# Will this change to a Trainium2 kernel pass its check?

The kernel runs 3 model parts in a row (starcoder3, gmlpb, pe) on the 8 cores of one Trainium2 chip. It is written with Tile and Bass and kept as a source tree under src/, which a build step joins into one file. The check builds it, runs it in the instruction-level simulator with the race detector on, and compares the outputs with a reference. The source before the change passes.

## The change

~~~diff
--- a/src/common/arena.py
+++ b/src/common/arena.py
@@ -1,7 +1,7 @@
 SIZES = {
     "w_q": 9216, "w_kv": 12288, "w_dn": 36864, "x": 6144, "x_own": 3072, "xr": 3840, "bo": 768, "w_up": 36864, "h": 24576, "h4": 6144,
     "mix_": 6144, "h2_": 6144, "w_o": 18432, "q": 3840, "k": 1280, "kv_own": 512, "kv_all": 4096, "kv": 2048, "kv4": 512,
-    "part0": 5120, "recv": 8192, "hid_own": 7680, "res": 7680, "part1": 5120, "x2rows": 6144, "rt_raw": 640, "rt_wide": 1280, "b_dn": 768,
+    "part0": 5120, "recv": 8192, "hid_own": 7680, "res": 7680, "part1": 5120, "x2rows": 6144, "cos_raw": 640, "cos_wide": 1280, "sin_raw": 640, "sin_wide": 1280, "b_dn": 768,
     "g_in": 24576, "g_out": 12288, "side": 4096, "gx": 1024, "gh": 512, "gate": 3072, "raw": 1024, "gated": 3072, "gt": 1536,
     "g_s": 3072, "b_s": 3072, "b_out": 1024, "b_in": 1024, "xb": 2048, "gy": 2048, "pos_rows": 1024, "pos_turn": 1024, "pos": 512,
     "pos_s": 512, "b_pos": 32, "gst": 32,
@@ -20,17 +20,18 @@
 END = I + 6144
 PLACES = (
     stack(A, "w_q0", "w_q1", "w_kv") | stack(A, "w_dn")
-    | stack(B, "x0", "x1", "x2", "x3", "x_own", "rt_raw", "rt_wide") | stack(B, "w_up") | stack(B, "p_qkv", "p_fold", "p_o", "p_up", "hp")
+    | stack(B, "x0", "x1", "x2", "x3", "x_own", "cos_raw", "cos_wide", "sin_raw", "sin_wide") | stack(B, "w_up") | stack(B, "p_qkv", "p_fold", "p_o", "p_up", "hp")
     | stack(C, "h", "h4") | stack(C, "h2_0", "h2_1", "h2_2", "h2_3", "h2_4")
-    | stack(C, "gh", "gate", "raw0", "raw1", "raw2", "gt", "g_s0", "b_s0", "g_s1", "b_s1", "b_out0", "b_out1", "b_in0", "b_in1", "xb", "gy0", "pos0", "pos1", "pos_s")
+    | stack(C, "g_s0", "b_s0", "b_out0", "b_in0", "pos0", "gh", "pos_s", "gt", "pos1") | stack(C + 12288, "gate", "raw0", "raw1", "raw2", "xb", "gy0", "g_s1", "b_s1", "b_out1", "b_in1")
     | stack(C, "px", "ph_own", "pqk", "pv", "p_mix", "p_xb", "p_xn", "p_h2own", "p_y", "p_ls_a", "p_b_o", "p_ls_m", "p_b_down", "p_hid")
     | stack(D, "mix_0", "mix_1", "mix_2", "mix_3", "mix_4", "w_o") | stack(D, "g_in", "g_out", "side0", "side1", "side2")
     | stack(D, "p_h2", "p_recv") | stack(D + 24576, "p_dn") | stack(D + 36864, "p_x2", "p_xd")
     | stack(F, "q", "k", "kv_own", "kv_all", "kv", "kv4") | stack(F, "part0", "recv", "p_m") | stack(G, "xr", "bo")
     | stack(G, "hid_own") | stack(H, "res") | stack(H, "part1", "gst0", "gst1", "b_pos0", "b_pos1", "pos_rows0") | stack(I, "x2rows")
 )
-SAME = {"x4": "mix_4", "gated": "gate", "pos_rows1": "pos_rows0", "pos_turn": "gt", "gx": "gt", "gy1": "gy0", "p_part": "p_qkv",
-        "mixg0": "raw0", "mixg1": "raw1", "p_low": "p_xb", "p_raw": "p_xn", "p_t": "p_xn"}
+SAME = {"x4": "mix_4", "gated": "gate", "pos_rows1": "pos_rows0", "pos_turn": "gt", "gx": "gt", "gy1": "b_out1", "p_part": "p_qkv",
+        "mixg0": "raw0", "mixg1": "raw1", "p_low": "p_xb", "p_raw": "p_xn", "p_t": "p_xn",
+        "p_cos_raw": "cos_raw", "p_cos_wide": "cos_wide", "p_sin_raw": "sin_raw", "p_sin_wide": "sin_wide"}
 class Arena:
     def __init__(self, cx, pool):
         self.cx, self.pool = cx, pool
--- a/src/common/linear.py
+++ b/src/common/linear.py
@@ -1,5 +1,6 @@
 def accumulate(cx, out, pairs, start=True, stop=True):
     last = len(pairs) - 1
     for i, (lhsT, rhs) in enumerate(pairs):
-        cx.nc.tensor.matmul(out, lhsT, rhs, start=start and i == 0, stop=stop and i == last)
+        ins = cx.nc.tensor.matmul(out, lhsT, rhs, start=start and i == 0, stop=stop and i == last)
+    return ins
 
--- a/src/common/rope.py
+++ b/src/common/rope.py
@@ -10,13 +10,16 @@
     kept = work.tile(shape, BF16, name="rope_k", tag="rope_k", bufs=1)
     cx.nc.vector.tensor_tensor(kept[:], q, cos, op=ALU.mult)
     cx.nc.vector.tensor_tensor(out, kept[:], turned[:], op=ALU.add)
-def table(cx, arena, psum, src, tiles, copies, store):
+def load(cx, arena, name, src, tiles, copies, queue):
     nc, n = cx.nc, src.shape[1]
-    raw = arena.tile("rt_raw", [128, tiles, n], BF16)
-    nc.scalar.dma_start(out=raw[:], in_=src.rearrange("(t p) n -> p t n", p=128))
-    wide = arena.tile("rt_wide", [128, tiles, 128], BF16)
+    raw = arena.tile(f"{name}_raw", [128, tiles, n], BF16)
+    queue.dma_start(out=raw[:], in_=src.rearrange("(t p) n -> p t n", p=128))
+    wide = arena.tile(f"{name}_wide", [128, tiles, 128], BF16)
     for view, sign in copies(wide):
         nc.gpsimd.tensor_scalar(view, raw[:], float(sign), None, op0=ALU.mult)
+    return wide
+def table(cx, psum, wide, tiles, store):
+    nc = cx.nc
     for t in range(tiles):
         ps = psum.tile([128, 128], BF16, name="rt_ps", tag="tp")
         nc.tensor.transpose(ps[:], wide[:, t, :], cx.t["eye"][:])
--- a/src/common/stream.py
+++ b/src/common/stream.py
@@ -7,13 +7,12 @@
     def load(self, tile, pairs, after=None, queue=None):
         tc, queue = self.cx.tc, queue or self.cx.nc.sync
         sem, self.turn = self.sems[self.turn % RING], self.turn + 1
-        with tc.tile_critical(name=f"load{self.turn}", done={(sem, 16 * len(pairs)): [tile]}):
+        with tc.tile_critical(name=f"load{self.turn}", done={(sem, 16 * len(pairs)): [tile]}) as section:
             for out, src in pairs:
-                ins = queue.dma_start(out=out, in_=src)
-                ins.then_inc(sem, 16)
-                if after is not None:
-                    dep = mybir.DependencyInfo(mybir.DependencyClass.Sync, mybir.DependencyReason.DATA)
-                    tc.add_manual_dep(ins.ins, after.ins.name, dep, reason="held back")
+                queue.dma_start(out=out, in_=src).then_inc(sem, 16)
+        if after is not None:
+            dep = mybir.DependencyInfo(mybir.DependencyClass.Sync, mybir.DependencyReason.DATA)
+            tc.add_manual_dep(section, after.ins.name, dep, reason="held back")
 def cut(tile, src, pieces):
     step = src.shape[1] // pieces
     return [(tile[:, i : i + step, :], src[:, i : i + step, :]) for i in range(0, src.shape[1], step)]
--- a/src/gmlpb/flow.py
+++ b/src/gmlpb/flow.py
@@ -8,14 +8,9 @@
     vec["pos"] = position.flipped(cx, arena, psum, rows, b)
     position.bias(cx, work, rows, b_pos, vec["b_s"])
     return vec
-def prepare_all(cx, arena, work, psum):
-    return [prepare(cx, arena, work, psum, b) for b in range(c.BLOCKS)]
-def run(cx, arena, work, psum, tail, vecs, x):
+def run(cx, arena, work, psum, tail, b, x, vec, w):
     table, at = tail
-    for b in range(c.BLOCKS):
-        w_in, w_out = weights.load(cx, arena, b)
-        x = block(cx, arena, work, psum, b, x, vecs[b], w_in, w_out, table, at[f"{c.L}g_a{b}"], at[f"{c.L}b_a{b}"])
-    return x
+    return block(cx, arena, work, psum, b, x, vec, *w, table, at[f"{c.L}g_a{b}"], at[f"{c.L}b_a{b}"])
 def block(cx, arena, work, psum, b, x, vec, w_in, w_out, table, gain, bias):
     nc = cx.nc
     h = expand.enter(cx, arena, work, psum, x, table, gain, bias)
--- a/src/gmlpb/position.py
+++ b/src/gmlpb/position.py
@@ -5,9 +5,9 @@
     rows = arena.tile(f"pos_rows{b}", [c.TOK, c.T], BF16)
     b_pos = arena.tile(f"b_pos{b}", [c.TOK, 1], BF16)
     for t in range(c.TILES):
-        mine, at = slice(t * c.SHARE, (t + 1) * c.SHARE), bass.ds(cx.rank * c.SHARE + t * P, c.SHARE)
-        cx.nc.sync.dma_start(out=rows[mine], in_=cx.ins[f"{c.L}w_pos{b}"][at, :])
-        cx.nc.sync.dma_start(out=b_pos[mine], in_=cx.ins[f"{c.L}b_pos{b}"][at, :], allow_slow_non_contiguous=True)
+        mine, at = slice(t * c.SHARE, (t + 1) * c.SHARE), bass.ds(cx.rank_on(cx.nc.gpsimd) * c.SHARE + t * P, c.SHARE)
+        cx.nc.gpsimd.dma_start(out=rows[mine], in_=cx.ins[f"{c.L}w_pos{b}"][at, :])
+        cx.nc.gpsimd.dma_start(out=b_pos[mine], in_=cx.ins[f"{c.L}b_pos{b}"][at, :], allow_slow_non_contiguous=True)
     return rows, b_pos
 def flipped(cx, arena, psum, rows, b):
     turn = arena.tile("pos_turn", [c.TOK, c.KEYS, P], BF16)
--- a/src/pe/flow.py
+++ b/src/pe/flow.py
@@ -6,10 +6,11 @@
 def tables(cx, arena, keep, psum):
     pairs = lambda w: [w[:].rearrange("p t (h i two) -> p t h i two", h=c.HEADS, two=2)[:, :, h, :, k] for h in range(c.HEADS) for k in range(2)]
     for n, signs in (("cos", (1, 1, 1, 1)), ("sin", (-1, 1, -1, 1))):
+        wide = rope.load(cx, arena, f"p_{n}", cx.ins[c.L + n], c.TILES, lambda w: zip(pairs(w), signs), cx.nc.gpsimd)
         out = cx.t[f"p_{n}"] = keep.tile([P, c.T], BF16, name=f"p_{n}")
         seen = out[:].rearrange("p (r t q) -> p t r q", r=CORES, t=c.TILES)
         store = lambda t, ps: cx.nc.scalar.copy(seen[:, t], ps[:].rearrange("p (r q) -> p r q", r=CORES))
-        rope.table(cx, arena, psum, cx.ins[c.L + n], c.TILES, lambda w: zip(pairs(w), signs), store)
+        rope.table(cx, psum, wide, c.TILES, store)
 def run(cx, arena, work, psum, tail, y):
     table, at = tail
     y = y[: c.TOK]
--- a/src/schedule.py
+++ b/src/schedule.py
@@ -5,6 +5,7 @@
 from src.common.vectors import ColumnTable
 from src.gmlpb import config as gc
 from src.gmlpb import flow as gflow
+from src.gmlpb import weights as gweights
 from src.pe import config as pc
 from src.pe import flow as pflow
 from src.starcoder3 import config as sc
@@ -28,16 +29,23 @@
     consts.identity(cx, keep)
     s = sflow.Flow(cx, arena, keep, work, psum)
     star = [sc.L + n for n in ("b_a", "g_a", "b_q", "b_k", "b_v", "g_m", "b_m", "b_up")]
-    s.begin(lambda: column_table(cx, keep, psum, "star", cx.nc.scalar, star))
+    s.begin(lambda: column_table(cx, keep, psum, "star", cx.nc.gpsimd, star))
     s.first_half()
     consts.row_picks(cx, keep, gc.FF // gc.WIDE, gc.TOK)
     names = [gc.L + n + str(b) for b in range(gc.BLOCKS) for n in ("g_a", "b_a")] + [pc.L + n for n in ("g_a", "b_a", "b_q", "b_k", "b_v", "g_m", "b_m", "b_up")]
-    s.second_half()
-    tail = column_table(cx, keep, psum, "tail", cx.nc.sync, names)
+    tail = column_table(cx, keep, psum, "tail", cx.nc.gpsimd, names)
+    w, vec = {}, {}
+    def loads(b):
+        w[b] = gweights.load(cx, arena, b)
+    def prepare(b):
+        vec[b] = gflow.prepare(cx, arena, work, psum, b)
+    s.second_half(lambda: loads(0), lambda: prepare(0))
     s.behind()
-    prepared = gflow.prepare_all(cx, arena, work, psum)
     cx.fill(5)
-    y = gflow.run(cx, arena, work, psum, tail, prepared, s.edge())
+    x = gflow.run(cx, arena, work, psum, tail, 0, s.edge(), vec[0], w[0])
+    loads(1)
+    prepare(1)
+    y = gflow.run(cx, arena, work, psum, tail, 1, x, vec[1], w[1])
     pflow.tables(cx, arena, keep, psum)
     y2 = pflow.run(cx, arena, work, psum, tail, y)
     s.store(y, y2)
--- a/src/starcoder3/flow.py
+++ b/src/starcoder3/flow.py
@@ -20,13 +20,16 @@
         for t in (2, 3, 4):
             self.x[t] = ln_in.load(cx, arena, t)
         self.st = ln_in.own_stats(cx, self.work, self.own)
+    def rope_loads(self):
+        cx = self.cx
+        halves = lambda w: (w[:, :, : c.HD // 2], w[:, :, c.HD // 2 :])
+        load = lambda n, signs: rope.load(cx, self.arena, n, cx.ins[c.L + n], c.TILES, lambda w: zip(halves(w), signs), cx.nc.scalar)
+        self.wide = {"cos": load("cos", (1, 1)), "sin": load("sin", (-1, 1))}
     def rope_tables(self):
         cx = self.cx
-        halves = lambda w: (w[:, :, : c.HD // 2], w[:, :, c.HD // 2 :])
-        for n, signs in (("cos", (1, 1)), ("sin", (-1, 1))):
+        for n, wide in self.wide.items():
             out = cx.t[n] = self.keep.tile([P, c.T], BF16, name=f"s_{n}")
-            store = lambda t, ps: cx.nc.scalar.copy(out[:, c.cols(t)], ps[:])
-            rope.table(cx, self.arena, self.psum, cx.ins[c.L + n], c.TILES, lambda w: zip(halves(w), signs), store)
+            rope.table(cx, self.psum, wide, c.TILES, lambda t, ps: cx.nc.scalar.copy(out[:, c.cols(t)], ps[:]))
     def norm_in(self, t):
         i = slice(t, t + 1)
         ln_in.scale(self.cx, self.x[t], self.rstd[:, i], self.shift[:, i], on_act=t in (1, 3))
@@ -54,6 +57,8 @@
         self.mixes = [arena.tile(f"mix_{t}", [P, CORES, c.HEADS, P], BF16) for t in range(c.TILES)]
         with phase(cx, "main", [every_x[:], every[:]] + [m[:] for m in self.mixes[: c.MAIN]], 3 + c.MAIN) as link:
             ln_in.share(link, every_x, self.st)
+            consts.rest(cx, self.keep)
+            self.rope_loads()
             self.bias, fold_bias = fold.biases(cx, self.keep, psum, self.table, self.at)
             for i in range(c.HEADS):
                 fold_bias(i)
@@ -63,7 +68,6 @@
             self.norm_in(0)
             self.norm_in(1)
             self.flips(0)
-            consts.rest(cx, self.keep)
             self.all_queries(0)
             self.norm_in(2)
             self.rope_tables()
@@ -114,7 +118,7 @@
             send = lambda t=t, own=own: link.gather(self.mixes[t][:], own[:], "R p j n -> S p R j n")
             units += [attention.Unit(self.cx, self.work, self.psum, t, j, own, self.bias[:, 4:5], send if j == c.HEADS - 1 else None) for j in range(c.HEADS)]
         attention.run(self.cx, units, idle)
-    def second_half(self):
+    def second_half(self, loads, prepare):
         cx, arena = self.cx, self.arena
         self.b_dn = self.keep.tile([P, c.COLS], BF16, name="b_dn")
         spread(cx, self.b_dn[:], cx.ins[c.L + "b_down"], P, cx.nc.gpsimd)
@@ -134,13 +138,15 @@
             self.norm_mid(1, link)
             self.project(3, link)
             self.norm_mid(2, link)
-            weights.down(cx, arena)
-            self.up(0, [0, 1, 2])
+            gate = self.up(0, [0, 1, 2])
+            weights.down(cx, arena, gate)
             self.norm_mid(3, link)
             self.up(0, [3, 4, 5])
             self.project(4, link)
+            loads()
             self.up(1)
             self.norm_mid(4, link)
+            prepare()
             for t in (2, 3):
                 self.down(t - 2, 0, part[:, t - 2, :])
                 self.up(t)
@@ -160,7 +166,8 @@
         link.deal(self.x2rows[c.rows(t)], xb[:], "R (S q) n -> S q R n")
     def up(self, t, chunks=range(c.FCHUNKS)):
         for f in chunks:
-            mlp.up(self.cx, self.psum, t, self.h2[t], f, self.col("b_up", f))
+            last = mlp.up(self.cx, self.psum, t, self.h2[t], f, self.col("b_up", f))
+        return last
     def down(self, t, b, out):
         mlp.down(self.cx, self.psum, t, b, out)
     def edge(self):
--- a/src/starcoder3/mlp.py
+++ b/src/starcoder3/mlp.py
@@ -4,8 +4,9 @@
 def up(cx, psum, t, h, f, bias):
     ps = psum.tile([P, P], F32, name="up_ps", tag="mm")
     w = cx.t["w_up"]
-    linear.accumulate(cx, ps[:], [(w[:, r * c.PARTS + i, c.cols(f)], h[:, r, i, :]) for r in range(CORES) for i in range(c.PARTS)])
+    last = linear.accumulate(cx, ps[:], [(w[:, r * c.PARTS + i, c.cols(f)], h[:, r, i, :]) for r in range(CORES) for i in range(c.PARTS)])
     cx.nc.scalar.activation(cx.t["hid_own"][:, f, c.cols(t)], ps[:], ACT.Gelu_apprx_tanh, bias=bias, scale=1.0)
+    return last
 def down(cx, psum, t, b, out):
     ps = psum.tile([P, c.BLOCK], F32, name="dn_ps", tag="mm")
     block = slice(b * c.BLOCK, (b + 1) * c.BLOCK)
~~~

## Review

The diff moves many arena tiles in src/common/arena.py, lets gy1 share b_out1, and splits region C at C + 12288. The first question is how stack, the region offsets and the Arena class place a tile, and which bytes now overlap.

~~~text
$ cat -n src/common/arena.py | sed -n '1,75p'
1	SIZES = {
2	    "w_q": 9216, "w_kv": 12288, "w_dn": 36864, "x": 6144, "x_own": 3072, "xr": 3840, "bo": 768, "w_up": 36864, "h": 24576, "h4": 6144,
3	    "mix_": 6144, "h2_": 6144, "w_o": 18432, "q": 3840, "k": 1280, "kv_own": 512, "kv_all": 4096, "kv": 2048, "kv4": 512,
4	    "part0": 5120, "recv": 8192, "hid_own": 7680, "res": 7680, "part1": 5120, "x2rows": 6144, "rt_raw": 640, "rt_wide": 1280, "b_dn": 768,
5	    "g_in": 24576, "g_out": 12288, "side": 4096, "gx": 1024, "gh": 512, "gate": 3072, "raw": 1024, "gated": 3072, "gt": 1536,
6	    "g_s": 3072, "b_s": 3072, "b_out": 1024, "b_in": 1024, "xb": 2048, "gy": 2048, "pos_rows": 1024, "pos_turn": 1024, "pos": 512,
7	    "pos_s": 512, "b_pos": 32, "gst": 32,
8	    "p_qkv": 6144, "p_fold": 3072, "p_o": 16384, "p_up": 8192, "p_dn": 8192, "hp": 3072, "p_m": 768, "p_h2": 6144, "p_recv": 16384,
9	    "px": 1024, "ph_own": 384, "pqk": 1536, "pv": 768, "p_mix": 768, "p_xb": 4096, "p_x2": 4096, "p_xn": 2048, "p_h2own": 768,
10	    "p_hid": 3072, "p_part": 6144, "p_xd": 4096, "p_y": 2048, "p_ls_a": 2048, "p_b_o": 2048, "p_ls_m": 2048, "p_b_down": 2048,
11	}
12	def size(name):
13	    return SIZES[name] if name in SIZES else SIZES[name.rstrip("0123456789")]
14	def stack(at, *names):
15	    out = {}
16	    for n in names:
17	        out[n], at = at, at + -(-size(n) // 32) * 32
18	    return out
19	A, B, C, D, F, G, H, I = 0, 36864, 73728, 104448, 153600, 167936, 175616, 183296
20	END = I + 6144
21	PLACES = (
22	    stack(A, "w_q0", "w_q1", "w_kv") | stack(A, "w_dn")
23	    | stack(B, "x0", "x1", "x2", "x3", "x_own", "rt_raw", "rt_wide") | stack(B, "w_up") | stack(B, "p_qkv", "p_fold", "p_o", "p_up", "hp")
24	    | stack(C, "h", "h4") | stack(C, "h2_0", "h2_1", "h2_2", "h2_3", "h2_4")
25	    | stack(C, "gh", "gate", "raw0", "raw1", "raw2", "gt", "g_s0", "b_s0", "g_s1", "b_s1", "b_out0", "b_out1", "b_in0", "b_in1", "xb", "gy0", "pos0", "pos1", "pos_s")
26	    | stack(C, "px", "ph_own", "pqk", "pv", "p_mix", "p_xb", "p_xn", "p_h2own", "p_y", "p_ls_a", "p_b_o", "p_ls_m", "p_b_down", "p_hid")
27	    | stack(D, "mix_0", "mix_1", "mix_2", "mix_3", "mix_4", "w_o") | stack(D, "g_in", "g_out", "side0", "side1", "side2")
28	    | stack(D, "p_h2", "p_recv") | stack(D + 24576, "p_dn") | stack(D + 36864, "p_x2", "p_xd")
29	    | stack(F, "q", "k", "kv_own", "kv_all", "kv", "kv4") | stack(F, "part0", "recv", "p_m") | stack(G, "xr", "bo")
30	    | stack(G, "hid_own") | stack(H, "res") | stack(H, "part1", "gst0", "gst1", "b_pos0", "b_pos1", "pos_rows0") | stack(I, "x2rows")
31	)
32	SAME = {"x4": "mix_4", "gated": "gate", "pos_rows1": "pos_rows0", "pos_turn": "gt", "gx": "gt", "gy1": "gy0", "p_part": "p_qkv",
33	        "mixg0": "raw0", "mixg1": "raw1", "p_low": "p_xb", "p_raw": "p_xn", "p_t": "p_xn"}
34	class Arena:
35	    def __init__(self, cx, pool):
36	        self.cx, self.pool = cx, pool
37	    def tile(self, name, shape, dtype, sub=0):
38	        t = self.pool.tile(shape, dtype, name=name, offset=PLACES[SAME.get(name, name)] + sub)
39	        self.cx.t[name] = t
40	        return t
~~~

Arena gives fixed offsets. In the new C region gy1, which has an entry of 2048 bytes in SIZES, starts where b_out1 does; g_s0 to pos1 lie over h2_0 and h2_1; cos_raw to sin_wide lie inside w_up and, by the B stack, p_up. In the star flow of the diff, where do h2, mixes, res and w_o have their last use relative to loads and prepare?

~~~text
$ cat -n src/starcoder3/flow.py | sed -n '100,179p'
100	        cx, t = self.cx, c.MAIN
101	        add, own = cx.filler.add, self.arena.tile("kv4", [P, 2, P], BF16)
102	        h = lambda k: cx.t["h4"][:, k, :]
103	        add(1.6, lambda: self.flips(t))
104	        add(1.6, lambda: qkv.key(cx, self.psum, h, own, self.bias[:, 3:4]))
105	        add(1.6, lambda: qkv.value(cx, self.psum, h, own))
106	        for j in range(c.HEADS):
107	            add(1.6, lambda j=j: self.queries(t, j))
108	        add(0.3, lambda: qkv.rotate_key(cx, self.work, self.psum, t))
109	        add(0.3, lambda: self.rotate(t))
110	    def attend(self, tiles, link, idle):
111	        units = []
112	        for t in tiles:
113	            own = self.work.tile([P, c.HEADS, P], BF16, name="mix_own", tag="mix_own")
114	            send = lambda t=t, own=own: link.gather(self.mixes[t][:], own[:], "R p j n -> S p R j n")
115	            units += [attention.Unit(self.cx, self.work, self.psum, t, j, own, self.bias[:, 4:5], send if j == c.HEADS - 1 else None) for j in range(c.HEADS)]
116	        attention.run(self.cx, units, idle)
117	    def second_half(self):
118	        cx, arena = self.cx, self.arena
119	        self.b_dn = self.keep.tile([P, c.COLS], BF16, name="b_dn")
120	        spread(cx, self.b_dn[:], cx.ins[c.L + "b_down"], P, cx.nc.gpsimd)
121	        self.stats = [self.keep.tile([P, CORES, 6], F32, name=f"sts{t}") for t in range(c.TILES)]
122	        self.h2 = [arena.tile(f"h2_{t}", [P, CORES, c.PARTS, P], BF16) for t in range(c.TILES)]
123	        self.x2rows = arena.tile("x2rows", [c.ROWS, CORES, c.COLS], BF16)
124	        self.recv = arena.tile("recv", [c.ROWS, CORES, c.BLOCK], BF16)
125	        arena.tile("hid_own", [P, c.FCHUNKS, c.T], BF16)
126	        outs = [v[:] for t in range(c.TILES) for v in (self.stats[t], self.h2[t])] + [self.x2rows[:], self.mixes[4][:], self.recv[: c.MAIN_ROWS]]
127	        part = arena.tile("part0", [P, c.TILES, c.BLOCK], BF16)
128	        with phase(cx, "main", outs, 3 * c.TILES + 2) as link:
129	            self.project(0, link)
130	            self.project(1, link)
131	            self.attend([4], link, 0)
132	            self.norm_mid(0, link)
133	            self.project(2, link)
134	            self.norm_mid(1, link)
135	            self.project(3, link)
136	            self.norm_mid(2, link)
137	            weights.down(cx, arena)
138	            self.up(0, [0, 1, 2])
139	            self.norm_mid(3, link)
140	            self.up(0, [3, 4, 5])
141	            self.project(4, link)
142	            self.up(1)
143	            self.norm_mid(4, link)
144	            for t in (2, 3):
145	                self.down(t - 2, 0, part[:, t - 2, :])
146	                self.up(t)
147	            for t in (2, 3):
148	                self.down(t, 0, part[:, t, :])
149	            link.deal(self.recv[: c.MAIN_ROWS], part[:, : c.MAIN, :], "R (S q) t n -> S (t q) R n")
150	        self.flat = self.x2rows[:].rearrange("p r n -> p (r n)")
151	    def project(self, t, link):
152	        own = self.work.tile([P, 1, 6], F32, name="st_own", tag="st_own")
153	        oproj.tile(self.cx, self.psum, t, self.mixes[t], own)
154	        link.gather(self.stats[t][:], own[:, 0, :], "R p s -> S p R s")
155	    def norm_mid(self, t, link):
156	        cx = self.cx
157	        h = ln_mid.tile(cx, self.work, self.psum, t, self.stats[t][:], self.table, self.at["g_m"], self.at["b_m"])
158	        link.gather(self.h2[t][:], h[:], "R p a n -> S p R a n")
159	        xb = oproj.row_share(cx, self.work, t, self.b_dn)
160	        link.deal(self.x2rows[c.rows(t)], xb[:], "R (S q) n -> S q R n")
161	    def up(self, t, chunks=range(c.FCHUNKS)):
162	        for f in chunks:
163	            mlp.up(self.cx, self.psum, t, self.h2[t], f, self.col("b_up", f))
164	    def down(self, t, b, out):
165	        mlp.down(self.cx, self.psum, t, b, out)
166	    def edge(self):
167	        x = self.flat[:, : c.BLOCK]
168	        mlp.total(self.cx, self.psum, self.recv, x, slice(0, c.MAIN_ROWS))
169	        return x[: c.MAIN_ROWS]
170	    def behind(self):
171	        add, cx = self.cx.filler.add, self.cx
172	        self.part, self.dealt = {}, []
173	        for f in range(c.FCHUNKS):
174	            add(1.6, lambda f=f: self.up(4, [f]))
175	        for b in range(c.BLOCKS):
176	            tiles = [4] if b == 0 else list(range(c.TILES))
177	            add(0, lambda b=b: self.open_block(b))
178	            for i, t in enumerate(tiles):
179	                add(1.6, lambda b=b, i=i, t=t: self.down(t, b, self.part[b][:, i, :]))
~~~

In src/gmlpb/flow.py, where is gy1 written against the last reads of b_out1 and b_in1?

~~~text
$ cat -n src/gmlpb/flow.py | sed -n '1,60p'
1	from src.common.base import ALU, BF16, CORES, F32, P
2	from src.common.exchange import phase
3	from src.gmlpb import config as c
4	from src.gmlpb import contract, expand, position, side, weights
5	def prepare(cx, arena, work, psum, b):
6	    vec = weights.vectors(cx, arena, b)
7	    rows, b_pos = position.load(cx, arena, b)
8	    vec["pos"] = position.flipped(cx, arena, psum, rows, b)
9	    position.bias(cx, work, rows, b_pos, vec["b_s"])
10	    return vec
11	def prepare_all(cx, arena, work, psum):
12	    return [prepare(cx, arena, work, psum, b) for b in range(c.BLOCKS)]
13	def run(cx, arena, work, psum, tail, vecs, x):
14	    table, at = tail
15	    for b in range(c.BLOCKS):
16	        w_in, w_out = weights.load(cx, arena, b)
17	        x = block(cx, arena, work, psum, b, x, vecs[b], w_in, w_out, table, at[f"{c.L}g_a{b}"], at[f"{c.L}b_a{b}"])
18	    return x
19	def block(cx, arena, work, psum, b, x, vec, w_in, w_out, table, gain, bias):
20	    nc = cx.nc
21	    h = expand.enter(cx, arena, work, psum, x, table, gain, bias)
22	    sides = [arena.tile(f"side{n}", [P, c.KEYS, c.WIDE], BF16) for n in range(c.SIDES)]
23	    raws = [arena.tile(f"raw{n}", [c.TOK, c.WIDE], BF16) for n in range(c.SIDES)]
24	    stats = arena.tile(f"gst{b}", [P, c.KEYS, 2], F32)
25	    with phase(cx, "main", [s[:] for s in sides] + [stats[:]], c.SIDES + 1) as link:
26	        for n in range(c.SIDES):
27	            expand.block(cx, psum, h, w_in, vec["b_in"], c.SIDES + n, raws[n][:])
28	            link.gather(sides[n][:], raws[n][:], "R t f -> S (R t f)", strict=False)
29	        own = side.statistics(cx, work, [r[:] for r in raws])
30	        link.gather(stats[:], own[:], "R t s -> S (R t s)", strict=False)
31	    gate = arena.tile("gate", [c.TOK, c.HALF], BF16)
32	    for n in range(c.SIDES):
33	        cols = c.block(n)
34	        expand.block(cx, psum, h, w_in, vec["b_in"], n, gate[:, cols])
35	        nc.vector.tensor_tensor(vec["g_s"][:, cols], vec["g_s"][:, cols], gate[:, cols], op=ALU.mult)
36	        nc.vector.tensor_tensor(vec["b_s"][:, cols], vec["b_s"][:, cols], gate[:, cols], op=ALU.mult)
37	    xb = arena.tile("xb", [c.TOK, c.D], F32)
38	    nc.gpsimd.tensor_tensor(xb[:], x, vec["b_out"][:], op=ALU.add)
39	    cx.fill(5)
40	    pos_s, means = side.scaled(cx, arena, work, vec["pos"], stats[:])
41	    center = side.center(cx, work, psum, pos_s, means)
42	    gated = arena.tile("gated", [c.TOK, c.HALF], BF16)
43	    gt = arena.tile("gt", [P, c.HALF // P, c.TOK], BF16)
44	    for n in range(c.SIDES):
45	        side.mix(cx, arena, psum, n, pos_s, sides[n], center, vec["g_s"], vec["b_s"], gated)
46	        contract.turn(cx, psum, gated, gt, n)
47	    y = arena.tile(f"gy{b}", [c.TOK, c.D], F32 if b == 0 else BF16)
48	    contract.out(cx, psum, gt, w_out, xb[:], y[:])
49	    return y[:]
~~~

Block reads b_out1 (line 38) and b_in1 (lines 27, 34) before it allocates gy1 at line 47 as BF16; res and h2_4 readers are not settled. Open hazards: early g_in over mixes, g_s0 over h2_0 inside the phase, ring counts, h2_4 under g_s1, filler order, p_up against p_cos. Which loads, fills and semaphore users exist?

~~~text
$ grep -rnE 'stream\.load|\.load\(|fill\(|filler|after=|RING|accumulate\(|rank_on|weights\.|drain|\.rank\b|"res"|"w_dn"' src
src/starcoder3/ln_mid.py:7:    norm.apply(cx, xn[:], cx.t["res"][:, t, :], mean, rstd)
src/starcoder3/flow.py:15:        weights.queries(cx, arena)
src/starcoder3/flow.py:16:        self.x = {0: ln_in.load(cx, arena, 0), 1: ln_in.load(cx, arena, 1)}
src/starcoder3/flow.py:19:        weights.keys_values(cx, arena)
src/starcoder3/flow.py:21:            self.x[t] = ln_in.load(cx, arena, t)
src/starcoder3/flow.py:80:            weights.out(cx, arena)
src/starcoder3/flow.py:88:            weights.up(cx, arena)
src/starcoder3/flow.py:92:            cx.fill(1.6)
src/starcoder3/flow.py:98:            cx.filler.drain()
src/starcoder3/flow.py:101:        add, own = cx.filler.add, self.arena.tile("kv4", [P, 2, P], BF16)
src/starcoder3/flow.py:137:            weights.down(cx, arena)
src/starcoder3/flow.py:171:        add, cx = self.cx.filler.add, self.cx
src/starcoder3/flow.py:203:        cx.filler.drain()
src/starcoder3/mlp.py:7:    linear.accumulate(cx, ps[:], [(w[:, r * c.PARTS + i, c.cols(f)], h[:, r, i, :]) for r in range(CORES) for i in range(c.PARTS)])
src/starcoder3/mlp.py:12:    linear.accumulate(cx, ps[:], [(cx.t["hid_own"][:, f, c.cols(t)], cx.t["w_dn"][:, f, block]) for f in range(c.FCHUNKS)])
src/starcoder3/mlp.py:17:    linear.accumulate(cx, ps[:], [(cx.t["eye"][rows, :top], every[rows, r, :]) for r in range(CORES)])
src/starcoder3/ln_in.py:15:            pairs.append((own[at : at + c.SHARE, :], cx.ins[c.L + "x"][bass.ds(cx.rank_on(queue) * c.SHARE + t * P, c.SHARE), h * HALF : (h + 1) * HALF]))
src/starcoder3/ln_in.py:16:        cx.stream.load(own, pairs, queue=queue)
src/starcoder3/ln_in.py:20:    cx.stream.load(x, [(x[:], cx.ins[c.L + "x"][c.cols(t), :])])
src/starcoder3/fold.py:16:        linear.accumulate(cx, ps[:], [(w(k)[:, lo : lo + P], ba[:, k : k + 1]) for k in range(c.CHUNKS)])
src/starcoder3/attention.py:24:        linear.accumulate(self.cx, mp[:], [(value(self.cx, self.first + i), self.pt[:, i, :]) for i in range(self.k)])
src/starcoder3/attention.py:38:        cx.fill(idle)
src/starcoder3/weights.py:6:def load(cx, arena, tile, shape, name, pieces, after=None):
src/starcoder3/weights.py:8:    cx.stream.load(t, cut(t, chunked(cx, name), pieces), after)
src/starcoder3/weights.py:14:        cx.stream.load(t, cut(t, src[:, i * half : (i + 1) * half, :], 2))
src/starcoder3/weights.py:17:    cx.stream.load(w, [(w[:, :, : c.HD], chunked(cx, "w_k")), (w[:, :, c.HD :], chunked(cx, "w_v"))])
src/starcoder3/weights.py:22:def down(cx, arena, after=None):
src/starcoder3/weights.py:23:    load(cx, arena, "w_dn", [P, c.FCHUNKS, c.D], "w_down", 3, after)
src/starcoder3/qkv.py:9:    linear.accumulate(cx, ps[:, j, :], [(cx.t[f"w_q{k // half}"][:, k % half, c.cols(j)], h[:, k, :]) for k in range(c.CHUNKS)])
src/starcoder3/qkv.py:19:    linear.accumulate(cx, ps[:], [(cx.t["w_kv"][:, k, : c.HD], h(k)) for k in range(c.CHUNKS)])
src/starcoder3/qkv.py:23:    linear.accumulate(cx, ps[:], [(h(k), cx.t["w_kv"][:, k, c.HD :]) for k in range(c.CHUNKS)])
src/starcoder3/qkv.py:26:    at = (cx.rank_on(cx.nc.tensor) % c.GROUP) * P
src/starcoder3/qkv.py:30:    at = (cx.rank_on(cx.nc.vector) // c.GROUP) * c.GROUP
src/starcoder3/oproj.py:9:    cx.stream.load(xr, [(xr[:], cx.ins[c.L + "x"].rearrange("(t p) n -> p t n", p=P)[:, :, bass.ds(cx.rank * c.COLS, c.COLS)])])
src/starcoder3/oproj.py:11:    res = arena.tile("res", [P, c.TILES, c.COLS], F32)
src/starcoder3/oproj.py:17:    linear.accumulate(cx, ps[:], [(m[:, r, j, :], w[:, r * c.HEADS + j, :]) for r in range(CORES) for j in range(c.HEADS)])
src/starcoder3/oproj.py:18:    res = cx.t["res"][:, t, :]
src/starcoder3/oproj.py:23:    cx.nc.gpsimd.tensor_tensor(xb[:], cx.t["res"][:, t, :], b_down[:], op=ALU.add)
src/pe/flow.py:16:    w, bias = weights.folded(cx, arena, work, psum, weights.qkv(cx, arena), table, at)
src/pe/flow.py:17:    weights.rest(cx, arena)
(88 lines in all)
~~~

What does the phase pass to tc.collective?

~~~text
$ cat -n src/common/exchange.py | sed -n '1,80p'
1	from contextlib import contextmanager
2	from src.common.base import CHIP
3	class Link:
4	    def __init__(self, cc):
5	        self.cc, self.free = cc, list(cc.sems)
6	    def _send(self, out, src, strict, **form):
7	        sem = self.free.pop(0)
8	        inc = self.cc.remote_dma_broadcast_einops(out, src, remote_sem=sem, strict_dest=strict, **form)
9	        self.cc.wait_inc(sem, inc, acquire=[out])
10	    def gather(self, every, mine, pattern, strict=True, sizes=None):
11	        self._send(every, mine, strict, repeat=pattern, sizes=sizes)
12	    def deal(self, mine, every, pattern, strict=True, sizes=None):
13	        self._send(mine, every, strict, rearrange=pattern, sizes=sizes)
14	@contextmanager
15	def phase(cx, stream, outs, sends):
16	    with cx.tc.collective(replica_groups=CHIP, shared_outs=outs, sems=sends, stream=stream) as cc:
17	        link = Link(cc)
18	        cx.filler.inside += 1
19	        yield link
20	        cx.filler.inside -= 1
21	        assert not link.free, f"{stream}: {len(link.free)} sends missing"
~~~

The phase passes shared_outs to tc.collective, and second_half lists all h2 tiles and mixes[4] there; the diff now places g_s0 over h2_0 and g_out over mix_4 before that phase closes. Where does the library define what a shared output holds, and until when?

~~~text
$ grep -rnE 'shared_outs|def collective|class Collective|def add_manual_dep|def tile_critical|def wait_inc|def remote_dma_broadcast_einops' lib/concourse
(library or docs, not printed)
~~~

The grep pointed to the collective's class in lib/concourse/tile.py near lines 671 to 980. It did not show how long a shared output is held. What does that class say about wait_inc with acquire?

~~~text
$ cat -n lib/concourse/tile.py | sed -n '690,769p'
(library or docs, not printed)
~~~

The diff calls pflow.tables after block 1 and renames its arena tiles to p_cos_raw, p_cos_wide, p_sin_raw and p_sin_wide; they lie at 64512 to 68352 in B, over p_up at 62464 to 70656. In what order do the pe flow lines use that region?

~~~text
$ cat -n src/pe/flow.py | sed -n '1,50p'
1	from src.common import rope
2	from src.common.base import ALU, BF16, CORES, P
3	from src.common.exchange import phase
4	from src.pe import attention, mlp, oproj, weights
5	from src.pe import config as c
6	def tables(cx, arena, keep, psum):
7	    pairs = lambda w: [w[:].rearrange("p t (h i two) -> p t h i two", h=c.HEADS, two=2)[:, :, h, :, k] for h in range(c.HEADS) for k in range(2)]
8	    for n, signs in (("cos", (1, 1, 1, 1)), ("sin", (-1, 1, -1, 1))):
9	        out = cx.t[f"p_{n}"] = keep.tile([P, c.T], BF16, name=f"p_{n}")
10	        seen = out[:].rearrange("p (r t q) -> p t r q", r=CORES, t=c.TILES)
11	        store = lambda t, ps: cx.nc.scalar.copy(seen[:, t], ps[:].rearrange("p (r q) -> p r q", r=CORES))
12	        rope.table(cx, arena, psum, cx.ins[c.L + n], c.TILES, lambda w: zip(pairs(w), signs), store)
13	def run(cx, arena, work, psum, tail, y):
14	    table, at = tail
15	    y = y[: c.TOK]
16	    w, bias = weights.folded(cx, arena, work, psum, weights.qkv(cx, arena), table, at)
17	    weights.rest(cx, arena)
18	    vec = weights.vectors(cx, arena)
19	    own = attention.enter(cx, arena, work, psum, y)
20	    h = arena.tile("hp", [P, CORES, c.HALF, c.TOK], BF16)
21	    with phase(cx, "main", [h[:]], 1) as link:
22	        link.gather(h[:], own[:], "R p k n -> S p R k n")
23	    cx.fill(4)
24	    q, k, v = attention.project(cx, arena, work, psum, h, w, bias)
25	    own = arena.tile("p_mix", [P, c.T], BF16)
26	    for head in range(c.HEADS):
27	        for t in range(c.TILES):
28	            attention.mix(cx, work, psum, q, k, v, own, head, t)
29	            cx.fill(1)
30	    xb = oproj.residual(cx, arena, y, vec)
31	    m = arena.tile("p_m", [P, CORES, c.TOK], BF16)
32	    with phase(cx, "main", [m[:]], 1) as link:
33	        link.deal(m[:], own[:], "R p (S n) -> S p R n")
34	    cx.fill(3)
35	    x2 = oproj.out(cx, arena, psum, m, xb, vec["ls_a"])
36	    own = oproj.enter(cx, arena, work, psum, x2, table, at[c.L + "g_m"], at[c.L + "b_m"])
37	    h = arena.tile("p_h2", [P, CORES, c.CHUNKS, c.TOK], BF16)
38	    with phase(cx, "main", [h[:]], 1) as link:
39	        link.gather(h[:], own[:], "R p k n -> S p R k n")
40	    cx.fill(5)
41	    hid = arena.tile("p_hid", [P, c.FCHUNKS, c.T], BF16)
42	    for f in range(c.FCHUNKS):
43	        mlp.up(cx, psum, h, f, table.col(at[c.L + "b_up"] + f), hid[:, f, :])
44	    xd = mlp.bias(cx, arena, x2, vec)
45	    part = arena.tile("p_part", [P, c.TILES, c.D], BF16)
46	    every = arena.tile("p_recv", [c.TOK, CORES, c.D], BF16)
47	    out = arena.tile("p_y", [c.TOK, c.D], BF16)
48	    with phase(cx, "main", [every[:]], 2) as link:
49	        for n in range(2):
50	            for j in range(c.TILES):
~~~

When are the queued units of behind, which hold up(4), drained against g_s1 at 96256 and h2_4 at 98304 to 104448?

~~~text
$ cat -n src/starcoder3/flow.py | sed -n '166,225p'
166	    def edge(self):
167	        x = self.flat[:, : c.BLOCK]
168	        mlp.total(self.cx, self.psum, self.recv, x, slice(0, c.MAIN_ROWS))
169	        return x[: c.MAIN_ROWS]
170	    def behind(self):
171	        add, cx = self.cx.filler.add, self.cx
172	        self.part, self.dealt = {}, []
173	        for f in range(c.FCHUNKS):
174	            add(1.6, lambda f=f: self.up(4, [f]))
175	        for b in range(c.BLOCKS):
176	            tiles = [4] if b == 0 else list(range(c.TILES))
177	            add(0, lambda b=b: self.open_block(b))
178	            for i, t in enumerate(tiles):
179	                add(1.6, lambda b=b, i=i, t=t: self.down(t, b, self.part[b][:, i, :]))
180	            add(0, lambda b=b: self.deal_block(b), talks=True)
181	    def open_block(self, b):
182	        self.part[b] = self.arena.tile(f"part{(b + 1) % 2}", [P, c.TILES, c.BLOCK], BF16)
183	    def deal_block(self, b):
184	        cx, part = self.cx, self.part[b]
185	        every = cx.nc.dram_tensor(f"recv{b}", [c.SHARE if b == 0 else c.ROWS, CORES, c.BLOCK], BF16)
186	        with phase(cx, "main", [every[:, :, :]], 1) as link:
187	            if b == 0:
188	                link.deal(every[:, :, :], part[:, 0, :], "R (S q) n -> S q R n")
189	            else:
190	                link.deal(every[:, :, :], part[:], "R (S q) t n -> S (t q) R n")
191	        self.dealt.append((b, every))
192	        if len(self.dealt) > 1:
193	            self.finish_block()
194	    def finish_block(self):
195	        b, src = self.dealt.pop(0)
196	        rows = slice(c.MAIN_ROWS if b == 0 else 0, c.ROWS)
197	        every = self.arena.tile("recv", [c.ROWS, CORES, c.BLOCK], BF16)
198	        self.cx.nc.sync.dma_start(out=every[rows], in_=src[:, :, :])
199	        x = self.flat[:, b * c.BLOCK : (b + 1) * c.BLOCK]
200	        mlp.total(self.cx, self.psum, every, x, rows) if b == 0 else mlp.total_on_dve(self.cx, every, x)
201	    def store(self, y1, y2):
202	        cx, outs = self.cx, self.cx.outs
203	        cx.filler.drain()
204	        self.finish_block()
205	        dram = [cx.nc.dram_tensor(f"y_all{i}", [CORES, n, w], BF16) for i, (n, w) in enumerate(((c.ROWS, c.D), (64, 512), (48, 1024)))]
206	        with phase(cx, "main", [d[:, :, :] for d in dram], 3) as link:
207	            for d, y in zip(dram, (self.flat, y1, y2)):
208	                link.gather(d[:, :, :], y, "R p n -> S R p n")
209	        for d, o in zip(dram, outs):
210	            for t in range(d.shape[1] // c.SHARE):
211	                cx.nc.sync.dma_start(out=o[t * P : (t + 1) * P, :].rearrange("(r q) n -> r q n", q=c.SHARE), in_=d[:, c.rows(t), :])
~~~

Closed from these lines: gy1 (102400 to 103424) lies above p_hid's end at 98432 (C + 24704), and tables precedes weights.rest. Wait_inc was shown; its shared_outs lifetime was not. In gmlpb, which fills do the called functions use, and which tiles do they allocate?

~~~text
$ grep -rnE 'fill|arena\.tile|dma_start|load|spread|def |vec\[' src/gmlpb
src/gmlpb/expand.py:4:def enter(cx, arena, work, psum, x, table, gain, bias):
src/gmlpb/expand.py:5:    xn = arena.tile("gx", [c.TOK, c.D], BF16)
src/gmlpb/expand.py:7:    cx.fill(3)
src/gmlpb/expand.py:9:    h = arena.tile("gh", [P, c.CHUNKS, c.TOK], BF16)
src/gmlpb/expand.py:13:def block(cx, psum, h, w_in, b_in, n, out):
src/gmlpb/side.py:4:def statistics(cx, work, sides):
src/gmlpb/side.py:13:def scaled(cx, arena, work, pos, every):
src/gmlpb/side.py:15:    out = arena.tile("pos_s", [P, c.KEYS, c.TOK], BF16)
src/gmlpb/side.py:21:def center(cx, work, psum, pos_s, means):
src/gmlpb/side.py:29:def mix(cx, arena, psum, n, pos_s, side, center, gain, bias, out):
src/gmlpb/side.py:32:    t = arena.tile(f"mixg{n % 2}", [c.TOK, c.WIDE], BF16)
src/gmlpb/contract.py:4:def flips(cx, arena, psum, gated):
src/gmlpb/contract.py:5:    return arena.tile("gt", [P, c.HALF // P, c.TOK], BF16)
src/gmlpb/contract.py:6:def turn(cx, psum, gated, gt, n):
src/gmlpb/contract.py:10:def out(cx, psum, gt, w_out, x, y):
src/gmlpb/config.py:13:def block(n):
src/gmlpb/flow.py:5:def prepare(cx, arena, work, psum, b):
src/gmlpb/flow.py:7:    rows, b_pos = position.load(cx, arena, b)
src/gmlpb/flow.py:8:    vec["pos"] = position.flipped(cx, arena, psum, rows, b)
src/gmlpb/flow.py:9:    position.bias(cx, work, rows, b_pos, vec["b_s"])
src/gmlpb/flow.py:11:def prepare_all(cx, arena, work, psum):
src/gmlpb/flow.py:13:def run(cx, arena, work, psum, tail, vecs, x):
src/gmlpb/flow.py:16:        w_in, w_out = weights.load(cx, arena, b)
src/gmlpb/flow.py:19:def block(cx, arena, work, psum, b, x, vec, w_in, w_out, table, gain, bias):
src/gmlpb/flow.py:22:    sides = [arena.tile(f"side{n}", [P, c.KEYS, c.WIDE], BF16) for n in range(c.SIDES)]
src/gmlpb/flow.py:23:    raws = [arena.tile(f"raw{n}", [c.TOK, c.WIDE], BF16) for n in range(c.SIDES)]
src/gmlpb/flow.py:24:    stats = arena.tile(f"gst{b}", [P, c.KEYS, 2], F32)
src/gmlpb/flow.py:27:            expand.block(cx, psum, h, w_in, vec["b_in"], c.SIDES + n, raws[n][:])
src/gmlpb/flow.py:31:    gate = arena.tile("gate", [c.TOK, c.HALF], BF16)
src/gmlpb/flow.py:34:        expand.block(cx, psum, h, w_in, vec["b_in"], n, gate[:, cols])
src/gmlpb/flow.py:35:        nc.vector.tensor_tensor(vec["g_s"][:, cols], vec["g_s"][:, cols], gate[:, cols], op=ALU.mult)
src/gmlpb/flow.py:36:        nc.vector.tensor_tensor(vec["b_s"][:, cols], vec["b_s"][:, cols], gate[:, cols], op=ALU.mult)
src/gmlpb/flow.py:37:    xb = arena.tile("xb", [c.TOK, c.D], F32)
src/gmlpb/flow.py:38:    nc.gpsimd.tensor_tensor(xb[:], x, vec["b_out"][:], op=ALU.add)
src/gmlpb/flow.py:39:    cx.fill(5)
src/gmlpb/flow.py:40:    pos_s, means = side.scaled(cx, arena, work, vec["pos"], stats[:])
src/gmlpb/flow.py:42:    gated = arena.tile("gated", [c.TOK, c.HALF], BF16)
src/gmlpb/flow.py:43:    gt = arena.tile("gt", [P, c.HALF // P, c.TOK], BF16)
src/gmlpb/flow.py:45:        side.mix(cx, arena, psum, n, pos_s, sides[n], center, vec["g_s"], vec["b_s"], gated)
src/gmlpb/flow.py:47:    y = arena.tile(f"gy{b}", [c.TOK, c.D], F32 if b == 0 else BF16)
(60 lines in all)
~~~

The diff hunk changes Stream.load and adds a manual dependency on the section. How many semaphores does the ring hold for w_dn, g_in and g_out, and how does the file treat reuse?

~~~text
$ cat -n src/common/stream.py | sed -n '1,25p'
1	from concourse import mybir
2	RING = 10
3	class Stream:
4	    def __init__(self, cx):
5	        self.cx, self.turn = cx, 0
6	        self.sems = [cx.tc.alloc_semaphore(f"stream{i}") for i in range(RING)]
7	    def load(self, tile, pairs, after=None, queue=None):
8	        tc, queue = self.cx.tc, queue or self.cx.nc.sync
9	        sem, self.turn = self.sems[self.turn % RING], self.turn + 1
10	        with tc.tile_critical(name=f"load{self.turn}", done={(sem, 16 * len(pairs)): [tile]}):
11	            for out, src in pairs:
12	                ins = queue.dma_start(out=out, in_=src)
13	                ins.then_inc(sem, 16)
14	                if after is not None:
15	                    dep = mybir.DependencyInfo(mybir.DependencyClass.Sync, mybir.DependencyReason.DATA)
16	                    tc.add_manual_dep(ins.ins, after.ins.name, dep, reason="held back")
17	def cut(tile, src, pieces):
18	    step = src.shape[1] // pieces
19	    return [(tile[:, i : i + step, :], src[:, i : i + step, :]) for i in range(0, src.shape[1], step)]
~~~

The lib grep pointed to lib/concourse/tile_rust.pyi lines 675 and 849. What does add_manual_dep accept as its first argument?

~~~text
$ cat -n lib/concourse/tile_rust.pyi | sed -n '672,696p'
(library or docs, not printed)
~~~

Ring has 10 semaphores and add_manual_dep takes an instruction and a name; what tile_critical yields was not shown. The grep shows fills in expand.enter and in block. Still open: how long a shared output of a collective is held, and what the section object is. Does the changed kernel pass the check?

## Verdict

1. The change loads block 0's weights and vectors inside second_half, defers block 1's vectors, repacks C, moves DMAs to gpsimd, and holds w_dn behind up(0, [0, 1, 2]).
2. Early loads: g_in and g_out lie over mix_0 to mix_4 and w_o. loads() follows project(4) in the changed second_half, so the waits point backward. g_s0 to pos1 end at C + 11776, inside h2_0 and h2_1 (C to C + 12288); prepare() follows up(0) and up(1). pos_rows0 lies in res, and prepare() follows norm_mid(4), which issues reads of res.
3. gy1 is BF16 and takes b_out1's bytes at C + 28672. b_out1 is read for xb at src/gmlpb/flow.py:38, before gy1 at line 47. p_hid ends at C + 24704, below gy1, which pe and store still read.
4. g_s1 to b_in1 reach h2_4 (C + 24576). up(4) comes from the filler; prepare(1) now follows block 0, whose fills likely finish those six units.
5. The tiles p_cos_raw to p_sin_wide come before p_up: tables precedes weights.rest.
6. The order of stream loads is kept and RING is 10.
7. Open: the lifetime of shared_outs h2_0 and mix_4 inside the phase, which weighs most, and the section passed to add_manual_dep. Both likely hold, the first since arrivals are waited for before the last readers.

Forecast: passes.

## The check

~~~text
tile_stack_starcoder3_gmlpb_pe.py: 38 modules, 1234 lines
Relative error of output 0 in the simulator: 4.948e-03
Relative error of output 1 in the simulator: 7.250e-03
Relative error of output 2 in the simulator: 7.746e-03
1 passed
~~~

## What the pass rests on

The check passed. The move of gy1 from gy0's bytes to b_out1's is a candidate: gy0 now sits at C + 20480, and p_b_down spans C + 19584 to C + 21632. What do the docs say of a tile allocated at an offset where an older tile still has later readers?

~~~text
$ grep -rnE 'offset=|released? (when|after|once|by)|overlap|waiting for tile slot' docs
(library or docs, not printed)
~~~

Where is p_b_down loaded and read?

~~~text
$ grep -rnE 'b_down|ls_m|b_o\b|def |vec\[' src/pe
src/pe/config.py:13:def cols(i):
src/pe/config.py:15:def block(n):
src/pe/flow.py:6:def tables(cx, arena, keep, psum):
src/pe/flow.py:14:def run(cx, arena, work, psum, tail, y):
src/pe/flow.py:36:    x2 = oproj.out(cx, arena, psum, m, xb, vec["ls_a"])
src/pe/flow.py:56:        mlp.total(cx, arena, psum, every, n, vec["ls_m"], xd, out)
src/pe/mlp.py:4:def up(cx, psum, h, f, bias, out):
src/pe/mlp.py:8:def down(cx, psum, hid, j, n, out):
src/pe/mlp.py:13:def bias(cx, arena, x2, vec):
src/pe/mlp.py:15:    cx.nc.gpsimd.tensor_tensor(out[:], vec["b_down"][:], vec["ls_m"][:], op=ALU.mult)
src/pe/mlp.py:18:def total(cx, arena, psum, every, n, ls, xd, out):
src/pe/attention.py:4:def enter(cx, arena, work, psum, y):
src/pe/attention.py:12:def project(cx, arena, work, psum, h, w, bias):
src/pe/attention.py:13:    def turned(i):
src/pe/attention.py:29:def mix(cx, work, psum, q, k, v, out, head, t):
src/pe/weights.py:5:def chunked(cx, name):
src/pe/weights.py:7:def qkv(cx, arena):
src/pe/weights.py:11:def folded(cx, arena, work, psum, w, table, at):
src/pe/weights.py:28:def rest(cx, arena):
src/pe/weights.py:32:def vectors(cx, arena):
src/pe/weights.py:34:    for n in ("ls_a", "b_o", "ls_m", "b_down"):
src/pe/oproj.py:4:def residual(cx, arena, y, vec):
src/pe/oproj.py:6:    cx.nc.gpsimd.tensor_tensor(xb[:], vec["b_o"][:], vec["ls_a"][:], op=ALU.mult)
src/pe/oproj.py:10:def out(cx, arena, psum, m, xb, ls):
src/pe/oproj.py:18:def enter(cx, arena, work, psum, x2, table, gain, bias):
~~~

The grep pointed to docs/trainium-docs/programming-models/02-tile.md lines 48 to 65: for tiles placed with offset=, the first write of a tile is held until older tiles that share its bytes have been used for the last time. In src/pe, p_b_down is loaded by vectors and read in mlp.bias; y's readers were not all shown. Does a late reader of the older tile make a cycle or only a delay?

~~~text
$ cat -n docs/trainium-docs/programming-models/02-tile.md | sed -n '46,68p'
(library or docs, not printed)
~~~

The grep of src/pe pointed to src/pe/weights.py lines 28 to 36. On which queue do the vector loads stand?

~~~text
$ cat -n src/pe/weights.py | sed -n '5,40p'
5	def chunked(cx, name):
6	    return cx.ins[c.L + name].rearrange("(k p) n -> p k n", p=P)
7	def qkv(cx, arena):
8	    w = arena.tile("p_qkv", [P, c.CHUNKS, 3 * P], BF16)
9	    cx.stream.load(w, [(w[:, :, c.cols(i)], chunked(cx, n)) for i, n in enumerate(("w_q", "w_k", "w_v"))])
10	    return w
11	def folded(cx, arena, work, psum, w, table, at):
12	    nc = cx.nc
13	    out = arena.tile("p_fold", [P, c.HALF, 3 * P], BF16)
14	    gain, b_a = at[c.L + "g_a"], at[c.L + "b_a"]
15	    for k in range(c.HALF):
16	        low = arena.tile("p_low", [P, 3 * P], F32, k % 2 * 12 * P)
17	        nc.vector.tensor_scalar(low[:], w[:, k, :], table.col(gain + k), None, op0=ALU.mult)
18	        nc.vector.scalar_tensor_tensor(out[:, k, :], w[:, k + c.HALF, :], table.col(gain + k + c.HALF), low[:], op0=ALU.mult, op1=ALU.add)
19	    ba = work.tile([P, c.CHUNKS], BF16, name="p_ba", tag="p_ba")
20	    nc.vector.tensor_copy(ba[:], table.cols[:, b_a : b_a + c.CHUNKS])
21	    bias = work.tile([P, 3], F32, name="p_bias", tag="p_bias")
22	    for i, n in enumerate(("b_q", "b_k", "b_v")):
23	        ps = psum.tile([P, 1], F32, name="pb_ps", tag="tp")
24	        linear.accumulate(cx, ps[:], [(w[:, k, c.cols(i)], ba[:, k : k + 1]) for k in range(c.CHUNKS)])
25	        nc.vector.tensor_tensor(bias[:, i : i + 1], ps[:], table.col(at[c.L + n]), op=ALU.add)
26	    nc.vector.tensor_scalar(bias[:, 0:1], bias[:, 0:1], c.SCALE, None, op0=ALU.mult)
27	    return out, bias
28	def rest(cx, arena):
29	    for n, t, k, width in (("w_o", "p_o", c.CHUNKS, c.D), ("w_up", "p_up", c.CHUNKS, c.FCHUNKS * P), ("w_down", "p_dn", c.FCHUNKS, c.D)):
30	        w = arena.tile(t, [P, k, width], BF16)
31	        cx.stream.load(w, [(w[:], chunked(cx, n))])
32	def vectors(cx, arena):
33	    out = {}
34	    for n in ("ls_a", "b_o", "ls_m", "b_down"):
35	        out[n] = arena.tile(f"p_{n}", [c.TOK, c.D], BF16)
36	        spread(cx, out[n][:], cx.ins[c.L + n], c.TOK, cx.nc.gpsimd)
37	    return out
~~~

The doc lines showed that, with offset=, the first write of a tile is held until older tiles that share its bytes have been used for the last time, and vectors loads p_b_down on gpsimd. That load might only be delayed. Does gy1 at g_s1's bytes, under p_hid, make a cycle?

The safety rests on where gy1 lies. Block 1's output is still sent by s.store after the pe kernel, and its bytes lie above the tiles of the pe stack in C, which end with p_hid at C + 24704. b_out1 starts at C + 28672. At g_s1 (C + 22528) gy1 falls inside p_hid (from C + 21632). The first write of p_hid then waits for the gather of y1 in the last phase, and that phase follows the p_recv phase on the stream main, whose sends need p_hid. Tile should find the cycle at the build.

~~~diff
--- a/src/common/arena.py
+++ b/src/common/arena.py
@@ -29,7 +29,7 @@
     | stack(F, "q", "k", "kv_own", "kv_all", "kv", "kv4") | stack(F, "part0", "recv", "p_m") | stack(G, "xr", "bo")
     | stack(G, "hid_own") | stack(H, "res") | stack(H, "part1", "gst0", "gst1", "b_pos0", "b_pos1", "pos_rows0") | stack(I, "x2rows")
 )
-SAME = {"x4": "mix_4", "gated": "gate", "pos_rows1": "pos_rows0", "pos_turn": "gt", "gx": "gt", "gy1": "b_out1", "p_part": "p_qkv",
+SAME = {"x4": "mix_4", "gated": "gate", "pos_rows1": "pos_rows0", "pos_turn": "gt", "gx": "gt", "gy1": "g_s1", "p_part": "p_qkv",
         "mixg0": "raw0", "mixg1": "raw1", "p_low": "p_xb", "p_raw": "p_xn", "p_t": "p_xn",
         "p_cos_raw": "cos_raw", "p_cos_wide": "cos_wide", "p_sin_raw": "sin_raw", "p_sin_wide": "sin_wide"}
 class Arena:
~~~

The build should stop with a deadlock from Tile's scheduler: p_hid would wait for a slot while gy1 is live on its bytes until the gather in s.store, which is ordered behind the sends that need p_hid. The simulator should not run.

~~~text
tile_stack_starcoder3_gmlpb_pe.py: 38 modules, 1234 lines
E   concourse.bass_interp.DeadlockException: Deadlock detected!
E   Tile p_hid_3921 (needed by I-3931, InstActivation from src/pe/mlp.py:7) is waiting for a slot of tag 'offset=95360 bytes=3072 bufs=1 align_bytes=32' of pool 'arena' (bufs=1); live tiles on the bytes of that tag's free slots: gy1_3347.
E   If tiles on the same bytes must be live at the same time, give one of them other bytes, for example with offset= or a larger ring window.
Core 0 deadlocked waiting for tile slot p_hid_3921 (space=SB, bytes=393216, tag=Some("offset=95360 bytes=3072 bufs=1 align_bytes=32_arena_97")) in I-3931
Core 0 deadlocked waiting for tile slot p_hid_3921 (space=SB, bytes=393216, tag=Some("offset=95360 bytes=3072 bufs=1 align_bytes=32_arena_97")) in I-3941
Core 0 deadlocked waiting for tile slot p_hid_3921 (space=SB, bytes=393216, tag=Some("offset=95360 bytes=3072 bufs=1 align_bytes=32_arena_97")) in I-3951
Core 0 deadlocked waiting for tile slot p_hid_3921 (space=SB, bytes=393216, tag=Some("offset=95360 bytes=3072 bufs=1 align_bytes=32_arena_97")) in I-3961
(cores stuck: [0]; every core's waits and its program are in check.log)
1 failed
~~~

## Why

In src/common/arena.py the change gives gy1 the bytes of b_out1, at C + 28672. Block 1 reads b_out1 for xb before it allocates gy1. p_hid ends below, at C + 24704, so gy1 can stay live through the pe part until s.store gathers it. With gy1 moved to the start of g_s1, C + 22528, inside p_hid, Tile's scheduler stopped the build: p_hid, needed at src/pe/mlp.py:7, waited for a slot while gy1 was live. That run bears out this placement alone; the runs do not isolate the early loads over h2_0, h2_1 and mix_4, or the section passed to add_manual_dep. In these runs the build deadlocked when block 1's output shared bytes with p_hid, and the kernel passed when that output lay clear of p_hid.

Read before the verdict: src/common/arena.py:1-75, src/starcoder3/flow.py:100-179, src/gmlpb/flow.py:1-60, src/common/exchange.py:1-80, lib/concourse/tile.py:690-769, src/pe/flow.py:1-50, src/starcoder3/flow.py:166-225, src/common/stream.py:1-25, lib/concourse/tile_rust.pyi:672-696.
